# Will this change to a Trainium2 kernel pass its check?

The kernel runs 3 model parts in a row (qwen306, citri, f5) on the 8 cores of one Trainium2 chip. It is written with Tile and Bass and kept as a source tree under src/, which a build step joins into one file. The check builds it, runs it in the instruction-level simulator with the race detector on, and compares the outputs with a reference. The source before the change passes.

## The change

~~~diff
--- a/src/citri/mix.py
+++ b/src/citri/mix.py
@@ -37,12 +37,9 @@
     m = s.dve(k.nc.vector.tensor_copy(k.t["h"][:, :, n : n + 1], k.consts.span(f"b_a{b}").unsqueeze(2)))
     s.ends_at(m, k.t["h"])
     return m
-def centred(k, s):
+def centred(k, s, own):
     nc, t, c, ar, n = k.nc, k.t, k.consts, k.arena, COLS[0]
     xc, tap = t["xc0"], c.where["taps0"][1]
-    own = own_columns(k, s)
-    k.late.project(s, "gate", 1, 4)
-    k.late.silu(s, 1, 4)
     s.pe.need(own)
     wide = lambda i: c.cols16[:, tap + i : tap + i + 1].to_broadcast([128, 128])
     m = chain(s, ar.bank(2)[:, 0:n], [(wide(j * CT + i), xc[:, i, j : j + n]) for i in range(CT) for j in range(TAPS)])
@@ -76,18 +73,21 @@
         if b == 0:
             layer_scale(k, s)
             cond = f5.silu_cond(k, s)
+            own = own_columns(k, s)
+            k.late.project(s, "gate", 1, 4)
+            rows = late.rows(k, s, 0, 64, 7)
+            k.late.silu(s, 1, 4)
         else:
             k.late.project(s, "up", 1, 2)
-            rows = late.rows(k, s, 0, 64, 1)
         sq, h = [], []
         gain = c.span(f"g_a{b}").unsqueeze(2)
-        for g, cen in enumerate(joined(k, s) if b else centred(k, s)):
+        for g, cen in enumerate(joined(k, s) if b else centred(k, s, own)):
             s.act.need(cen)
             sq.append(s.act(nc.scalar.activation(part("sq", g), part("cen", g), ACT.Square)))
             s.dve.need(cen)
             h.append(s.dve(nc.vector.tensor_tensor(out=part("h", g), in0=part("cen", g), in1=gain[:, 3 * g : 3 * g + 3].to_broadcast([128, 3, n]), op=ALU.mult)))
-        if b:
-            rows()
+        if b == 0:
+            copied = rows()
         up = []
         items = [k.stream.use(s, f"cup{b}{g}") for g in range(3)]
         def project(g, tiles, k0=0, k1=CT):
@@ -118,7 +118,7 @@
         if b:
             k.late.project(s, "gate", 2, 7)
         else:
-            s.pe.need(spreaded)
+            s.pe.need(spreaded, copied)
             ahead = [conv(k, s, 1, AHEAD[g], lambda i: t["xc0"][:, i, 2:], g) for g in range(2)]
             s.ends_at(ahead[1], t["dg1"], t["xc0"])
             mod = f5.modulate(k, s, ar.bank(AHEAD[1])[:, 384:390], cond)
@@ -184,6 +184,7 @@
                 k.late.silu(s, 2, 7)
         s.ends_at(m, ar.psum[0], ar.psum[2], *([t["yb"]] if b else []))
         if b:
+            s.sp.need(y[-1])
             residual(k, s)
         else:
             s.ends_at(kept, ar.psum[3])
--- a/src/citri/plan.py
+++ b/src/citri/plan.py
@@ -38,7 +38,7 @@
     "y1T": (21824, [P, 6, 88], BF16),
 }
 IN_RING = {"y1all": (114688, [P, 8, 768], BF16)}
-PLACES = {"cup10": WORK + 36864, "cup11": WORK + 43008, "cup12": 40960, "cdown10": 47104, "cse1": 57344, "cdown11": 114688, "cdown12": 120832}
+PLACES = {"cup10": WORK + 36864, "cup11": WORK + 43008, "cup12": 57344, "cdown10": 114688, "cdown11": 120832, "cdown12": 6144, "cse1": 12288}
 def loads(ins):
     def cut(k):
         return lambda t: t[:, 0:3072].rearrange("p (k n) -> p k n", k=k)
@@ -54,5 +54,5 @@
             (lambda t: t[0:96, 576:1344], ins[f"citri_w_ex{b}"][:, :]),
         ]
     up0, up1, up2, down0, down1, down2, se = block(1)
-    return list(block(0)), [up1, up0, up2, down0, se, down1, down2]
+    return list(block(0)), [up1, up0, up2, down0, down1, down2, se]
 
--- a/src/f5/plan.py
+++ b/src/f5/plan.py
@@ -50,8 +50,8 @@
     **{f"y2all{i}": (36864 + 4096 * i, [64, 8, WIDE], BF16) for i in range(PARTS)},
 }
 PLACES = {
-    "fqkv": 0, "fup1": 6144, "fup0": 14336, "fwo0": 57344, "fwo1": 65536,
-    "fup2": 73728, "fup3": 81920, "fdown0": 40960, "fdown1": 90112, "fdown2": 98304, "fdown3": 106496,
+    "fqkv": 0, "fup0": 15360, "fup1": 23552, "fwo0": 31744, "fwo1": 57344, "fup2": 65536, "fup3": 73728,
+    "fdown0": 81920, "fdown1": 90112, "fdown2": 98304, "fdown3": 106496,
 }
 def loads(ins):
     def cut(k, a=0, b=None):
@@ -63,5 +63,5 @@
     wo = [(f"fwo{j}", 4096, [(cut(4), rows(ins["f5_w_o"][512 * j : 512 * (j + 1), :]))]) for j in range(2)]
     up = [(f"fup{j}", 4096, [(cut(8), rows(ins["f5_w_up"][:, 512 * j : 512 * (j + 1)]))]) for j in range(4)]
     down = [(f"fdown{j}", 4096, [(cut(4), rows(ins["f5_w_down"][512 * j : 512 * (j + 1), :]))]) for j in range(4)]
-    return mod, [qkv, *up[:2], *wo, *up[2:], *down]
+    return mod, [qkv, up[0], *wo, *up[1:], *down]
 
--- a/src/qwen306/late.py
+++ b/src/qwen306/late.py
@@ -71,6 +71,7 @@
             m = s.act(nc.scalar.copy(q[f"y0all{i}"][lo:hi, 0], wide[lo:hi, c0:c1]))
             s.ends_at(m, q[f"y0all{i}"])
         s.ends_at(m, k.arena.psum[bank // 2])
+        return m
     return take
 def finish(k):
     nc, q = k.nc, k.q
--- a/src/qwen306/plan.py
+++ b/src/qwen306/plan.py
@@ -52,7 +52,7 @@
     "rb": (30720, [P, 128], F32),
     "y0T": (31232, [P, 8, 128], BF16),
 }
-IN_RING = {f"y0all{i}": (at, [P, 8, c1 - c0], BF16) for i, (at, (c0, c1)) in enumerate(zip((22528, 28672, 34816), PIECES))}
+IN_RING = {f"y0all{i}": (at, [P, 8, c1 - c0], BF16) for i, (at, (c0, c1)) in enumerate(zip((40960, 47104, 53248), PIECES))}
 FIRST = [f"w{w}" for w, _, _ in QKV] + [f"wo{j}" for j in range(4)]
 def loads(ins):
     def cut(k):
--- a/src/schedule.py
+++ b/src/schedule.py
@@ -42,7 +42,7 @@
     vectors(k)
     with exchange(k, q["mixRB"][:], q["mixRA"][:], sems=2) as x:
         Woven(k).run()
-        k.stream.fill("cup01")
+        k.stream.fill("cup02")
         own_x(k)
         for sem, half in enumerate("BA"):
             x.all_to_all([tuple(q[f"mix{side}{half}"][:].rearrange("p r h t -> p r (h t)") for side in "RS")], "R p S f -> S p R f", sem=sem)
@@ -52,23 +52,25 @@
     with exchange(k, q["partR0"][:], q["partR1"][:], k.t["eA"][:], sems=3) as x:
         qmlp.partner_pass(k, x)
         qmlp.finish(k)
-        k.stream.fill("cdown10")
+        k.stream.fill("cup10")
         halo.gather(k, x, 2)
 def citri(k):
     t, f = k.t, k.f
     mod = (f["mod"][:].rearrange("p (r f) -> p r f", r=8), f["modS"][:], "R p f -> S p R f")
-    with exchange(k, t["parts"][:], mod[0], sems=2) as x:
+    y0 = qwen_output.rows(k, 0, 64)
+    with exchange(k, t["parts"][:], mod[0], *(out[:, 1:] for out, _ in y0), sems=3) as x:
         block(k, 0)
-        k.stream.fill("cse1")
+        k.stream.fill("cup12")
         sums(k, x)
         x.all_gather(mod, sem=1)
-    gate(k, 0, "fup1")
+        x.to_zero(y0, sem=2)
+    gate(k, 0, "fqkv")
     entry = [(f["hA"][:].rearrange("p r k t -> p r (k t)"), f["hS"][:].rearrange("p k t -> p (k t)"), "R p f -> S p R f"), (f["rsA"][:], f["rsS"][:], "R p f -> S p R f")]
-    y0 = qwen_output.rows(k, 0, 64)
-    with exchange(k, t["parts"][:], *(out for out, _, _ in entry), *(out[:, 1:] for out, _ in y0), sems=4) as x:
+    with exchange(k, t["parts"][:], *(out for out, _, _ in entry), sems=3) as x:
         block(k, 1)
+        k.stream.fill("fup0")
+        qwen_output.store(k, "A")
         sums(k, x)
-        x.to_zero(y0, sem=3)
         gate(k, 1, None, lambda s: setup.prepare(k, s), lambda s, i, ready: setup.mean(k, s, i, ready))
         f5_attention.centre(k)
         x.gather_each(entry[0], sem=1)
@@ -87,11 +89,9 @@
     outs = [out[:, 1:] for out, _ in (*parts, *rows)]
     with exchange(k, *outs, stream="out", sems=PARTS + 1) as x:
         x.enter_zero(*outs)
-        x.to_zero(rows, sem=PARTS, entered=True)
         f5_mlp.mlp(k)
-        qwen_output.store(k, "A")
+        x.to_zero(rows, *([part] for part in parts), entered=True)
         citri_output.store(k)
         qwen_output.store(k, "B")
-        x.to_zero(*([part] for part in parts), entered=True)
     f5_output.store(k)
 
~~~

## Review

The diff moves own_columns, project and late.rows in src/citri/mix.py into the b == 0 branch, and shifts ring places in three plan files. Which order of instructions and needs do block 0 and block 1 of src/citri/mix.py have around these hunks?

~~~text
$ cat -n src/citri/mix.py | sed -n '20,99p'
20	def three(bank, n):
21	    return bank[:, 0 : 3 * n].rearrange("p (k n) -> p k n", k=3)
22	def conv(k, s, b, bank, x, g):
23	    n, dg = COLS[b], k.t[f"dg{b}"]
24	    for i in range(3 * g, 3 * g + 3):
25	        m = chain(s, cols(k.arena.bank(bank), i % 3, n), [(dg[:, j * CT + i, :], x(i)[:, j : j + n]) for j in range(TAPS)])
26	    return s.pe(m)
27	def layer_scale(k, s):
28	    nc, t, c = k.nc, k.t, k.consts
29	    for b in (0, 1):
30	        m = s.dve(nc.vector.tensor_scalar(out=t["lsh"][:, b, :], in0=c.span(f"ls{b}"), scalar1=0.5, scalar2=None, op0=ALU.mult))
31	    s.dve.need(m)
32	    for b in (0, 1):
33	        m = s.dve(nc.vector.tensor_tensor(out=t["lsb"][:, b, :], in0=t["lsh"][:, b, :], in1=c.span(f"b_down{b}"), op=ALU.mult))
34	    s.ends_at(m, t["lsh"], t["lsb"])
35	def last_column(k, s, b):
36	    n = COLS[b]
37	    m = s.dve(k.nc.vector.tensor_copy(k.t["h"][:, :, n : n + 1], k.consts.span(f"b_a{b}").unsqueeze(2)))
38	    s.ends_at(m, k.t["h"])
39	    return m
40	def centred(k, s):
41	    nc, t, c, ar, n = k.nc, k.t, k.consts, k.arena, COLS[0]
42	    xc, tap = t["xc0"], c.where["taps0"][1]
43	    own = own_columns(k, s)
44	    k.late.project(s, "gate", 1, 4)
45	    k.late.silu(s, 1, 4)
46	    s.pe.need(own)
47	    wide = lambda i: c.cols16[:, tap + i : tap + i + 1].to_broadcast([128, 128])
48	    m = chain(s, ar.bank(2)[:, 0:n], [(wide(j * CT + i), xc[:, i, j : j + n]) for i in range(CT) for j in range(TAPS)])
49	    s.act.need(s.pe(m))
50	    m = s.act(nc.scalar.activation(t["mean"][:, 0:n], ar.bank(2)[:, 0:n], ACT.Copy, scale=-1.0 / C))
51	    s.dve.need(m)
52	    last_column(k, s, 0)
53	    for g in range(2):
54	        done = conv(k, s, 0, g, lambda i: xc[:, i, :], g)
55	        s.dve.need(done)
56	        cen = s.dve(nc.vector.tensor_tensor(out=t["cen"][:, 3 * g : 3 * g + 3, 0:n], in0=three(ar.bank(g), n), in1=t["mean"][:, 0:n].unsqueeze(1).to_broadcast([128, 3, n]), op=ALU.add))
57	        yield cen
58	    s.ends_at(done, t["dg0"], c.cols16)
59	    s.ends_at(cen, ar.psum[0], t["mean"])
60	def joined(k, s):
61	    nc, t, n = k.nc, k.t, COLS[1]
62	    for g in range(2):
63	        bank = three(k.arena.bank(AHEAD[g]), n)
64	        for i in range(3 * g, 3 * g + 3):
65	            m = s.dve(nc.vector.scalar_tensor_tensor(out=t["cen"][:, i, 0:n], in0=bank[:, i % 3, :], scalar=t["g1"][:, i : i + 1], in1=t[f"cx{g}"][:, i % 3, :], op0=ALU.mult, op1=ALU.add))
66	        cen = t["cen"][:, 3 * g : 3 * g + 3, 0:n]
67	        s.dve.need(m)
68	        m = s.dve(nc.vector.scalar_tensor_tensor(out=cen, in0=k.arena.bank(0)[:, 0:n].unsqueeze(1).to_broadcast([128, 3, n]), scalar=-BACK, in1=cen, op0=ALU.mult, op1=ALU.add))
69	        yield m
70	    s.ends_at(m, t["cx0"], t["cx1"], k.arena.psum[0])
71	def block(k, b):
72	    nc, t, c, ar = k.nc, k.t, k.consts, k.arena
73	    n = COLS[b]
74	    part = lambda name, g: t[name][:, 3 * g : 3 * g + 3, 0:n]
75	    with Section(k, f"citri_mix{b}") as s:
76	        if b == 0:
77	            layer_scale(k, s)
78	            cond = f5.silu_cond(k, s)
79	        else:
80	            k.late.project(s, "up", 1, 2)
81	            rows = late.rows(k, s, 0, 64, 1)
82	        sq, h = [], []
83	        gain = c.span(f"g_a{b}").unsqueeze(2)
84	        for g, cen in enumerate(joined(k, s) if b else centred(k, s)):
85	            s.act.need(cen)
86	            sq.append(s.act(nc.scalar.activation(part("sq", g), part("cen", g), ACT.Square)))
87	            s.dve.need(cen)
88	            h.append(s.dve(nc.vector.tensor_tensor(out=part("h", g), in0=part("cen", g), in1=gain[:, 3 * g : 3 * g + 3].to_broadcast([128, 3, n]), op=ALU.mult)))
89	        if b:
90	            rows()
91	        up = []
92	        items = [k.stream.use(s, f"cup{b}{g}") for g in range(3)]
93	        def project(g, tiles, k0=0, k1=CT):
94	            s.pe.need(items[g][1])
95	            for i in tiles:
96	                pairs = [(cols(blocks(items[g][0].t, CT)[:, kk, :], i), t["h"][:, kk, 0 : n + 1]) for kk in range(k0, k1)]
97	                m = chain(s, cols(ar.bank(4 + g), i, n + 1), pairs, [h[kk // 3] for kk in range(k0, k1)], first=not k0, more=k1 < CT)
98	            return m
99	        for k0 in (0, 3):
~~~

Those lines show block 0 computing banks 0 to 2 and the up products in banks 4 to 6, with rows() after the h products in block 1, which the diff moves to block 0; the conv step of the diff lies further down. Following late.rows(k, s, 0, 64, 7) of the diff: which banks, tiles and waits do rows, project and silu use in src/qwen306/late.py?

~~~text
$ cat -n src/qwen306/late.py | sed -n '1,80p'
1	from concourse import mybir
2	from src.common.mm import blocks, chain, cols, turn_blocks
3	from src.common.order import Section
4	from src.qwen306.config import EARLY, HT, KT, LATE, PIECES
5	ALU, ACT = mybir.AluOpType, mybir.ActivationFunctionType
6	N = 2 * LATE
7	class Late:
8	    def __init__(self, k):
9	        self.k, self.marks = k, {}
10	    def mark(self, s, key, mark):
11	        self.marks[key] = s, mark
12	        return mark
13	    def need(self, s, lane, *keys):
14	        lane.need(*(m for of, m in map(self.marks.get, keys) if of is s))
15	    def four(self, bank):
16	        return self.k.arena.bank(bank)[:, 0 : 4 * N]
17	    def sil(self, g):
18	        return self.k.q[f"silL{g % 2}"]
19	    def project(self, s, name, g, bank):
20	        k, h = self.k, self.k.q["h2L"]
21	        item, loaded = k.stream.use(s, f"{name}{g}")
22	        s.pe.need(loaded)
23	        for i in range(4):
24	            m = chain(s, cols(k.arena.bank(bank), i, N), [(cols(blocks(item.t, KT)[:, kk, :], i), h[:, :, kk, :]) for kk in range(KT)])
25	        m = self.mark(s, (name, g), s.pe(m))
26	        k.stream.free(s, f"{name}{g}", m)
27	        s.ends_at(m, h)
28	        return m
29	    def silu(self, s, g, bank):
30	        nc, sil = self.k.nc, self.sil(g)
31	        self.need(s, s.act, ("gate", g))
32	        m = s.act(nc.scalar.activation(sil[:], self.four(bank), ACT.Tanh, scale=0.5))
33	        s.dve.need(m)
34	        m = self.mark(s, ("silu", g), s.dve(nc.vector.scalar_tensor_tensor(out=sil[:], in0=sil[:], scalar=1.0, in1=self.four(bank), op0=ALU.add, op1=ALU.mult)))
35	        s.ends_at(m, sil, self.k.arena.psum[bank // 2])
36	        return m
37	    def product(self, s, g, bank):
38	        hid = self.k.q["hidL"]
39	        self.need(s, s.dve, ("up", g), ("silu", g))
40	        m = s.dve(self.k.nc.vector.scalar_tensor_tensor(out=hid[:, 4 * g : 4 * g + 4, :].rearrange("p k n -> p (k n)"), in0=self.sil(g)[:], scalar=0.5, in1=self.four(bank), op0=ALU.mult, op1=ALU.mult))
41	        s.ends_at(m, hid, self.sil(g), self.k.arena.psum[bank // 2])
42	        return m
43	    def down(self, s, half, bank):
44	        k, hid = self.k, self.k.q["hidL"]
45	        items = [k.stream.use(s, f"down{j}")[0].t for j in range(HT // 4)]
46	        for i in range(4):
47	            pairs = [(cols(blocks(items[kk // 4], 4)[:, kk % 4, :], 4 * half + i), hid[:, kk, :]) for kk in range(HT)]
48	            m = chain(s, cols(k.arena.bank(bank), i, N), pairs)
49	        m = self.mark(s, ("down", half), s.pe(m))
50	        for j in range(HT // 4):
51	            k.stream.free(s, f"down{j}", m)
52	        s.ends_at(m, hid)
53	    def take(self, s, half, bank):
54	        nc, q, four = self.k.nc, self.k.q, slice(4 * half, 4 * half + 4)
55	        acc = self.four(bank).rearrange("p (k n) -> p k n", k=4)
56	        self.need(s, s.act, ("down", half))
57	        m = s.act(nc.scalar.copy(q["partSL"][:, four, :], acc[:, :, LATE:N]))
58	        s.ends_at(m, q["partSL"])
59	        s.dve.need(m)
60	        m = s.dve(nc.vector.tensor_tensor(out=q["xL"][:, four, :], in0=acc[:, :, 0:LATE], in1=q["xL"][:, four, :], op=ALU.add))
61	        s.ends_at(m, q["xL"], self.k.arena.psum[bank // 2])
62	def rows(k, s, lo, hi, bank, ready=None):
63	    nc, q = k.nc, k.q
64	    s.pe.need(ready)
65	    wide = k.arena.bank16(bank)
66	    done = s.pe(turn_blocks(s, wide, [q["y0T"][:, kk, 0:hi] for kk in range(KT)]))
67	    s.ends_at(done, q["y0T"], k.consts.ident)
68	    def take():
69	        s.act.need(done)
70	        for i, (c0, c1) in enumerate(PIECES):
71	            m = s.act(nc.scalar.copy(q[f"y0all{i}"][lo:hi, 0], wide[lo:hi, c0:c1]))
72	            s.ends_at(m, q[f"y0all{i}"])
73	        s.ends_at(m, k.arena.psum[bank // 2])
74	    return take
75	def finish(k):
76	    nc, q = k.nc, k.q
77	    with Section(k, "qwen_late") as s:
78	        m = s.dve(nc.vector.tensor_tensor(out=q["y0T"][:, :, EARLY:128], in0=q["xL"][:], in1=q["partRL"][:], op=ALU.add))
79	        s.ends_at(m, q["xL"], q["partRL"])
80	        rows(k, s, 64, 128, 6, m)()
~~~

The same lines of src/citri/mix.py stop at line 99, so the order after the up products is still unread. Following the hunk of the diff at need(spreaded, copied): which banks do conv, modulate and gate use from line 99 on, and what releases bank 7?

~~~text
$ cat -n src/citri/mix.py | sed -n '99,178p'
99	        for k0 in (0, 3):
100	            for g in range(3):
101	                project(g, (0,), k0, k0 + 3)
102	        rest = rstd_diagonal(k, s, [t["sq"][:, i, :] for i in range(CT)], [sq[i // 3] for i in range(CT)], n, BACK, EPS, 3, t["rs"], t["diag"])
103	        next(rest)
104	        for g in range(2):
105	            up.append(s.pe(project(g, range(1, 4))))
106	        def bias(g):
107	            s.dve.need(up[g])
108	            added = ar.bank(4 + g)[:, 0 : 4 * n + 4].rearrange("p (k n) -> p k n", k=4)[:, :, n]
109	            return s.dve(nc.vector.tensor_tensor(out=t["bias"][:, 4 * g : 4 * g + 4], in0=added, in1=c.span(f"b_up{b}")[:, 4 * g : 4 * g + 4], op=ALU.add))
110	        biased = [bias(0)]
111	        rstd, m = spread(k, s, t["diag"], n, 3, next(rest))
112	        s.dve.need(m)
113	        spreaded = s.dve(nc.vector.tensor_copy(t["rstd"][:, 0:n], rstd))
114	        s.ends_at(spreaded, ar.psum[1])
115	        up.append(s.pe(project(2, range(1, 4))))
116	        for j in range(3):
117	            k.stream.free(s, f"cup{b}{j}", up[j])
118	        if b:
119	            k.late.project(s, "gate", 2, 7)
120	        else:
121	            s.pe.need(spreaded)
122	            ahead = [conv(k, s, 1, AHEAD[g], lambda i: t["xc0"][:, i, 2:], g) for g in range(2)]
123	            s.ends_at(ahead[1], t["dg1"], t["xc0"])
124	            mod = f5.modulate(k, s, ar.bank(AHEAD[1])[:, 384:390], cond)
125	        gelu, summed = [], []
126	        pre = [t[f"pre{g}"][:, :, 0:n] if g < 2 else t["cen"][:, 0:4, 0:n] for g in range(3)]
127	        for g in range(3):
128	            if g:
129	                biased.append(bias(g))
130	            s.dve.need(up[g], spreaded, h[1], sq[1])
131	            m = s.dve(nc.vector.tensor_tensor(out=pre[g], in0=ar.bank(4 + g)[:, 0 : 4 * n + 4].rearrange("p (k n) -> p k n", k=4)[:, :, 0:n], in1=t["rstd"][:, 0:n].unsqueeze(1).to_broadcast([128, 4, n]), op=ALU.mult))
132	            s.act.need(m, biased[g])
133	            for i in range(4 * g, 4 * g + 4):
134	                out = nc.scalar.activation(t["hid"][:, i, 0:n], pre[g][:, i % 4, :], ACT.Gelu_apprx_tanh, bias=t["bias"][:, i : i + 1])
135	            gelu.append(s.act(out))
136	        s.ends_at(m, t["rstd"], ar.psum[3])
137	        s.ends_at(gelu[1], t["pre0"], t["pre1"])
138	        s.ends_at(gelu[2], t["bias"], t["cen"])
139	        for g in range(3):
140	            four = slice(4 * g, 4 * g + 4)
141	            s.dve.need(gelu[g])
142	            for e, at in enumerate((slice(A_AT[b], A_AT[b] + 64), slice(B_AT[b], B_AT[b] + 16))):
143	                m = s.dve(nc.vector.tensor_reduce(out=t["sums"][:, four, e], in_=t["hid"][:, four, at], axis=AX.X, op=ALU.add))
144	            s.dve.need(m)
145	            summed.append(s.dve(nc.vector.tensor_copy(t["hid"][:, four, n : n + 2], t["sums"][:, four, :])))
146	        s.ends_at(summed[2], t["sums"])
147	        downs = [k.stream.use(s, f"cdown{b}{j}") for j in range(3)]
148	        w = lambda kk, i: cols(blocks(downs[kk // 4][0].t, 4)[:, kk % 4, :], i)
149	        first, pooled = ar.bank(0)[:, 0 : 3 * n + 6], ar.bank(4)[:, 0:6]
150	        def add(acc, i, g, c0, last):
151	            for kk in range(4 * g, 4 * g + 4):
152	                m = nc.tensor.matmul(acc, w(kk, i), t["hid"][:, kk, c0 : n + 2], start=False, stop=last and kk == HT - 1)
153	            return m
154	        y = []
155	        for g in range(3):
156	            s.pe.need(summed[g], downs[g][1])
157	            for acc in (first, pooled) if g == 0 else ():
158	                nc.tensor.matmul(acc, ar.warm[:, 0:128], ar.warm[:, 0 : acc.shape[1]], start=True, stop=False)
159	            for i in range(3):
160	                m = add(cols(first, i, n + 2), i, g, 0, i == 2)
161	            y = [s.pe(m)] * 3 if g == 2 else []
162	            for i in range(3):
163	                m = add(cols(pooled, i, 2), i + 3, g, n, i == 2)
164	        pool = s.pe(m)
165	        for i in range(3, CT - 1):
166	            y.append(s.pe(chain(s, y_of(k, b, i), [(w(kk, i), t["hid"][:, kk, 0:n]) for kk in range(HT)])))
167	        if b == 0:
168	            kept = after(k, s, ahead, mod)
169	        s.dve.need(pool)
170	        for h0, acc in enumerate((first.rearrange("p (i e) -> p i e", i=3)[:, :, n : n + 2], pooled.rearrange("p (i e) -> p i e", i=3))):
171	            m = s.dve(nc.vector.tensor_reduce(out=t["part"][:, 3 * h0 : 3 * h0 + 3], in_=acc, axis=AX.X, op=ALU.add))
172	        s.ends_at(m, t["part"])
173	        s.pe.need(m)
174	        s.act.need(m)
175	        y.append(s.pe(chain(s, y_of(k, b, CT - 1), [(w(kk, CT - 1), t["hid"][:, kk, 0:n]) for kk in range(HT)])))
176	        for i in range(CT):
177	            s.act.need(y[i])
178	            out = t["yb"][:, i, 0:n] if b else t[f"y16{i // 3}"][:, i % 3, 0:n]
~~~

src/qwen306/late.py 62 to 74 show rows() writing its bank (7 in the diff) on s.pe, a PE mark that ends y0T, then copies on s.act that end each y0all and the bank's pair; conv in block 0 follows need(spreaded, copied). Hazards: bank 7, bytes 40960 on in the ring, and fill order. Following the src/schedule.py hunks: in what order do fills, exchanges, stores and sections run?

~~~text
$ cat -n src/schedule.py | sed -n '18,97p'
18	from src.qwen306 import plan as qplan
19	from src.qwen306.attention import Woven
20	from src.qwen306.oproj import own_x
21	from src.qwen306.start import start, vectors
22	def plans(k):
23	    plan = k.arena.plan
24	    k.q = plan(qplan.TABLE, "q") | plan(qplan.IN_RING, "q", 0)
25	    k.t = plan(cplan.TABLE, "c") | plan(cplan.IN_RING, "c", 0)
26	    k.f = plan(fplan.TABLE, "f") | plan(fplan.KEPT, "f", KEEP)
27	    blocks, (mod, rest) = cplan.loads(k.ins), fplan.loads(k.ins)
28	    k.stream.plan([*qplan.loads(k.ins), *blocks[0], *mod], long=qplan.FIRST)
29	    k.stream.plan(blocks[1], cplan.PLACES)
30	    k.stream.plan(rest, fplan.PLACES)
31	    k.late = late.Late(k)
32	def run(k):
33	    plans(k)
34	    qwen(k)
35	    citri(k)
36	    f5(k)
37	def qwen(k):
38	    q = k.q
39	    start(k)
40	    k.rank(POOL)
41	    k.stream.fill("down0")
42	    vectors(k)
43	    with exchange(k, q["mixRB"][:], q["mixRA"][:], sems=2) as x:
44	        Woven(k).run()
45	        k.stream.fill("cup01")
46	        own_x(k)
47	        for sem, half in enumerate("BA"):
48	            x.all_to_all([tuple(q[f"mix{side}{half}"][:].rearrange("p r h t -> p r (h t)") for side in "RS")], "R p S f -> S p R f", sem=sem)
49	    k.rank(DVE)
50	    k.rank(SP)
51	    qmlp.own_pass(k)
52	    with exchange(k, q["partR0"][:], q["partR1"][:], k.t["eA"][:], sems=3) as x:
53	        qmlp.partner_pass(k, x)
54	        qmlp.finish(k)
55	        k.stream.fill("cdown10")
56	        halo.gather(k, x, 2)
57	def citri(k):
58	    t, f = k.t, k.f
59	    mod = (f["mod"][:].rearrange("p (r f) -> p r f", r=8), f["modS"][:], "R p f -> S p R f")
60	    with exchange(k, t["parts"][:], mod[0], sems=2) as x:
61	        block(k, 0)
62	        k.stream.fill("cse1")
63	        sums(k, x)
64	        x.all_gather(mod, sem=1)
65	    gate(k, 0, "fup1")
66	    entry = [(f["hA"][:].rearrange("p r k t -> p r (k t)"), f["hS"][:].rearrange("p k t -> p (k t)"), "R p f -> S p R f"), (f["rsA"][:], f["rsS"][:], "R p f -> S p R f")]
67	    y0 = qwen_output.rows(k, 0, 64)
68	    with exchange(k, t["parts"][:], *(out for out, _, _ in entry), *(out[:, 1:] for out, _ in y0), sems=4) as x:
69	        block(k, 1)
70	        sums(k, x)
71	        x.to_zero(y0, sem=3)
72	        gate(k, 1, None, lambda s: setup.prepare(k, s), lambda s, i, ready: setup.mean(k, s, i, ready))
73	        f5_attention.centre(k)
74	        x.gather_each(entry[0], sem=1)
75	        f5_attention.norm(k, lambda s: citri_output.own_rows(k, s))
76	        x.gather_each(entry[1], sem=2, wait=True)
77	def f5(k):
78	    f, q, rows = k.f, k.q, citri_output.rows(k)
79	    with exchange(k, f["mA"][:], q["partRL"][:], *(out[:, 1:] for out, _ in rows), sems=3) as x:
80	        x.to_partner((q["partRL"][:], q["partSL"][:]), sem=1)
81	        x.to_zero(rows, sem=2)
82	        f5_attention.qkv(k)
83	        f5_attention.attention(k)
84	        x.all_to_all([(f["mA"][:], f["mS"][:])], "R p S t -> S p R t")
85	    late.finish(k)
86	    parts, rows = [(f[f"y2all{i}"][:], f[f"y2all{i}"][:, 0]) for i in range(PARTS)], qwen_output.rows(k, 64, 128)
87	    outs = [out[:, 1:] for out, _ in (*parts, *rows)]
88	    with exchange(k, *outs, stream="out", sems=PARTS + 1) as x:
89	        x.enter_zero(*outs)
90	        x.to_zero(rows, sem=PARTS, entered=True)
91	        f5_mlp.mlp(k)
92	        qwen_output.store(k, "A")
93	        citri_output.store(k)
94	        qwen_output.store(k, "B")
95	        x.to_zero(*([part] for part in parts), entered=True)
96	    f5_output.store(k)
~~~

The rows() lines name y0all, whose ring offset the diff moves to 40960, and the plan hunks move eleven or more weights. Following PLACES and IN_RING of the diff: which offsets does src/ give for ring tenants, and where are fill, use and free defined?

~~~text
$ grep -rnE 'PLACES|IN_RING|^PIECES|^(EARLY|LATE|WORK|AHEAD|RING|PARTS|WIDE)\b|def (fill|use|free|ends_at|need|to_zero|enter_zero|all_gather|exchange|store|residual|own_columns|enter|gather_each|y_of|after)\b' src
src/citri/mix.py:17:def y_of(k, b, i):
src/citri/mix.py:195:def after(k, s, ahead, mod):
src/citri/mix.py:202:def residual(k, s):
src/citri/config.py:4:WIDE = 96
src/citri/config.py:10:AHEAD = (3, 7)
src/citri/output.py:18:def store(k):
src/citri/plan.py:40:IN_RING = {"y1all": (114688, [P, 8, 768], BF16)}
src/citri/plan.py:41:PLACES = {"cup10": WORK + 36864, "cup11": WORK + 43008, "cup12": 40960, "cdown10": 47104, "cse1": 57344, "cdown11": 114688, "cdown12": 120832}
src/citri/halo.py:19:def own_columns(k, s):
src/schedule.py:24:    k.q = plan(qplan.TABLE, "q") | plan(qplan.IN_RING, "q", 0)
src/schedule.py:25:    k.t = plan(cplan.TABLE, "c") | plan(cplan.IN_RING, "c", 0)
src/schedule.py:29:    k.stream.plan(blocks[1], cplan.PLACES)
src/schedule.py:30:    k.stream.plan(rest, fplan.PLACES)
src/qwen306/config.py:10:EARLY, LATE = 80, 48
src/qwen306/config.py:13:PIECES = (0, 384), (384, 768), (768, 1024)
src/qwen306/output.py:5:def store(k, half):
src/qwen306/plan.py:55:IN_RING = {f"y0all{i}": (at, [P, 8, c1 - c0], BF16) for i, (at, (c0, c1)) in enumerate(zip((22528, 28672, 34816), PIECES))}
src/qwen306/attention.py:6:EARLY = 3
src/qwen306/late.py:13:    def need(self, s, lane, *keys):
src/common/arena.py:4:RING = 126 * 1024
src/common/arena.py:6:WORK = KEEP + 8192
src/common/stream.py:26:    def fill(self, last):
src/common/stream.py:50:    def use(self, s, name):
src/common/stream.py:54:    def free(self, s, name, mark):
src/common/order.py:12:    def need(self, *marks):
src/common/order.py:35:    def ends_at(self, mark, *tensors):
src/common/exchange.py:6:def exchange(k, *outs, stream=None, sems=1):
src/common/exchange.py:15:    def all_gather(self, *moves, sem=0):
src/common/exchange.py:18:    def gather_each(self, *moves, sem=0, wait=False):
src/common/exchange.py:38:    def enter_zero(self, *outs):
src/common/exchange.py:42:    def to_zero(self, *moves, sem=0, after=None, entered=False):
src/f5/config.py:7:PARTS, WIDE = 4, 256
src/f5/output.py:3:def store(k):
src/f5/plan.py:52:PLACES = {
~~~

Those lines show the offsets before the change, RING as 129024 and AHEAD as (3, 7), so with the diff conv in block 0 takes bank 7 after need(spreaded, copied); y0all starts at 40960 in the diff. Following the fill and use definitions that the grep pointed to: what does a fill wait on before it overwrites a ring span, and how is a placed load ordered behind the span's earlier tenants?

~~~text
$ cat -n src/common/stream.py | sed -n '1,64p'
1	from src.common.arena import BF16, P, RING
2	from src.common.order import Section
3	SEMS = 12
4	SHORT = 1024
5	class Item:
6	    def __init__(self, name, cols, parts, long):
7	        self.name, self.cols, self.parts, self.long = name, cols, parts, long
8	        self.at = self.t = self.sem = self.mark = self.section = self.freed = None
9	class Stream:
10	    def __init__(self, kit):
11	        self.kit = kit
12	        self.sems = [kit.tc.alloc_semaphore(f"ring{i}") for i in range(SEMS)]
13	        self.items, self.order, self.issued, self.head = {}, [], 0, 0
14	    def plan(self, loads, elsewhere={}, long=()):
15	        for name, cols, parts in loads:
16	            self.items[name] = item = Item(name, cols, parts, name in long)
17	            item.at, item.sem = elsewhere.get(name), self.sems[len(self.order) % SEMS]
18	            if item.at is None:
19	                item.at = self.head if self.head + 2 * cols <= RING else 0
20	                self.head = item.at + (2 * cols + 31) // 32 * 32
21	            item.t = self.kit.arena.at(f"w_{name}", [P, cols], BF16, item.at)
22	            self.order.append(item)
23	    def overwritten(self, item):
24	        end = item.at + 2 * item.cols
25	        return [o for o in self.order[: self.order.index(item)] if o.at < end and item.at < o.at + 2 * o.cols]
26	    def fill(self, last):
27	        with Section(self.kit, f"stream_{last}") as s:
28	            self.pump(s, last)
29	    def pump(self, s, last, engine=None):
30	        while self.issued < len(self.order):
31	            item = self.order[self.issued]
32	            self.issued += 1
33	            for before in self.overwritten(item):
34	                assert before.freed, f"{item.name} would overwrite {before.name}, still in use"
35	                if before.freed[0] is s:
36	                    s.sp.need(before.freed[1])
37	            for out, src in self.pieces(item):
38	                item.mark = s.dma(item.sem, out, src, engine)
39	            item.section = s
40	            s.ends_at(item.mark, item.t)
41	            if item.name == last:
42	                return item
43	    def pieces(self, item):
44	        for view, src in item.parts:
45	            out = view(item.t)
46	            n = out.shape[-1]
47	            halves = [(0, n // 2), (n // 2, n)] if 2 * n > SHORT and not item.long else [(0, n)]
48	            for c0, c1 in halves:
49	                yield out[..., c0:c1], src[..., c0:c1]
50	    def use(self, s, name):
51	        item = self.items[name]
52	        assert item.section is not None, f"{name} is not loaded yet"
53	        return item, (item.mark if item.section is s else None)
54	    def free(self, s, name, mark):
55	        self.items[name].freed = (s, mark)
56	        s.ends_at(mark, self.items[name].t)
~~~

The earlier grep places to_zero, enter_zero and exchange in src/common/exchange.py, and the src/schedule.py hunks show the diff dropping sem=PARTS for rows and giving y0 sem 2. Following to_zero: which semaphore does each move take, who waits on it, and what orders the peers' entry before a remote write?

~~~text
$ cat -n src/common/exchange.py | sed -n '1,75p'
1	from contextlib import contextmanager
2	from concourse import mybir
3	from concourse.replica_groups import CoreAddress, get_dma_mask_from_physical, logical_to_physical_core_id
4	ALL = [list(range(8))]
5	@contextmanager
6	def exchange(k, *outs, stream=None, sems=1):
7	    with k.tc.collective(replica_groups=ALL, shared_outs=list(outs), sems=sems, stream=stream, alternate_barrier_sems=True) as cc:
8	        yield Group(k, cc)
9	class Group:
10	    def __init__(self, k, cc):
11	        self.k, self.cc = k, cc
12	    def all_to_all(self, pairs, pattern, sem=0):
13	        inc = sum(self.cc.remote_dma_broadcast_einops(out, src, remote_sem=self.cc.sems[sem], rearrange=pattern) for out, src in pairs)
14	        self.cc.wait_inc(self.cc.sems[sem], inc, acquire=[out for out, _ in pairs])
15	    def all_gather(self, *moves, sem=0):
16	        inc = sum(self.cc.remote_dma_broadcast_einops(out, src, remote_sem=self.cc.sems[sem], repeat=pattern) for out, src, pattern in moves)
17	        self.cc.wait_inc(self.cc.sems[sem], inc, acquire=[out for out, _, _ in moves])
18	    def gather_each(self, *moves, sem=0, wait=False):
19	        for got, (out, src, pattern) in zip(self.cc.sems[sem:], moves):
20	            inc = self.cc.remote_dma_broadcast_einops(out, src, remote_sem=got, repeat=pattern)
21	            self.cc.wait_inc(got, inc, acquire=[out], block_collective=wait and out is moves[-1][0])
22	    def arms(self):
23	        for arm in self.k.tc.SwitchCoreId([mybir.EngineType.Pool]):
24	            rank, me = arm.logical % 8, arm.pa.phys
25	            def route(to, frm=me, arm=arm, rank=rank):
26	                phys = logical_to_physical_core_id(arm.logical - rank + to, arm.node_id_4)
27	                at = CoreAddress.from_physical(phys)
28	                return dict(pid=at.pnc, routing_id=at.rid, dma_engine_mask=get_dma_mask_from_physical(frm, phys))
29	            yield arm, rank, route
30	    def to_partner(self, *moves, sem=0):
31	        for _, rank, route in self.arms():
32	            way = route(rank ^ 1)
33	            for got, (out, src) in zip(self.cc.sems[sem:], moves):
34	                self.cc.remote_dma(out, src, remote_sem=got, **way)
35	            inc = way["dma_engine_mask"].bit_count()
36	        for got, (out, _) in zip(self.cc.sems[sem:], moves):
37	            self.cc.wait_inc(got, inc, acquire=[out])
38	    def enter_zero(self, *outs):
39	        for _, rank, _ in self.arms():
40	            if not rank:
41	                self.cc.wait_entry_barrier(synchronizes=list(outs))
42	    def to_zero(self, *moves, sem=0, after=None, entered=False):
43	        for arm, rank, route in self.arms():
44	            if not rank and not entered:
45	                self.cc.wait_entry_barrier(synchronizes=[out[:, 1:] for move in moves for out, _ in move])
46	            for got, move in zip(self.cc.sems[sem:], moves):
47	                if rank:
48	                    way = route(0)
49	                    sent = {} if after is None else dict(local_sem=self.cc.sems[after])
50	                    for out, src in move:
51	                        self.cc.remote_dma(out[:, rank], src, remote_sem=got, **way, **sent)
52	                    if sent:
53	                        self.cc.wait_inc(sent["local_sem"], len(move) * way["dma_engine_mask"].bit_count(), acquire_for_writing=[src for _, src in move], block_collective=True)
54	                else:
55	                    peers = [logical_to_physical_core_id(arm.logical + r, arm.node_id_4) for r in range(1, 8)]
56	                    inc = sum(route(0, frm=p)["dma_engine_mask"].bit_count() for p in peers)
57	                    self.cc.wait_inc(got, inc * len(move), acquire=[out[:, 1:] for out, _ in move])
~~~

The f5 and citri tables and the qwen weights before them are unread. Following IN_RING and loads of src/qwen306/plan.py in the diff: in which order do gate, up and down weights enter the ring?

~~~text
$ cat -n src/qwen306/plan.py | sed -n '8,80p'
8	    "ropeB": (24576, [P, 8, 2, 128], BF16),
9	    "cos": (32768, [P, 8, 64], BF16),
10	    "sin": (33792, [P, 8, 64], BF16),
11	    "gain": (35840, [P, 256], BF16),
12	    "ga16": (36352, [P, 8], BF16),
13	    "ga": (36384, [P, 8], F32),
14	    "qk": (36864, [P, 2, 384], BF16),
15	    "t1": (38400, [P, 2, 384], BF16),
16	    "t2": (39936, [P, 2, 384], BF16),
17	    "rop": (41472, [P, 2, 384], BF16),
18	    "junkx0": (43008, [P, 1024], BF16),
19	    "junkx1": (16384, [P, 1024], BF16),
20	    "junk": (28672, [P, 2, 384], BF16),
21	    "stat": (45056, [P, 128], F32),
22	    "qkT": (45568, [P, 3, 1024], BF16),
23	    "V": (30208, [P, 8, 130], BF16),
24	    "mix": (34816, [P, 2, 256], BF16),
25	    "peak": (36416, [P, 16], F32),
26	    "rinv": (36480, [P, 16], F32),
27	    **{f"prob{i}": (4096 * i, [P, 2, 1024], BF16) for i in range(2)},
28	    "probT": (8192, [P, 2, 2048], BF16),
29	    "wsq": (53760, [P, 2048], BF16),
30	    "wsk": (64000, [P, 1024], BF16),
31	    "wsv": (18432, [P, 1024], BF16),
32	    **{f"mix{side}{half}": (at, [P, 8, 2, 64], BF16)
33	       for side, half, at in (("S", "A", 53760), ("S", "B", 55808), ("R", "A", 57856), ("R", "B", 59904))},
34	    "xo": (61952, [P, 1024], BF16),
35	    "xoT": (64000, [P, 8, 128], BF16),
36	    "x2T": (0, [P, 8, 128], F32),
37	    "sqT": (16384, [P, 8, 128], BF16),
38	    "h2T": (18432, [P, 8, 128], BF16),
39	    "hidO": (20480, [P, 12, EARLY], BF16),
40	    "hidP": (4096, [P, 12, EARLY], BF16),
41	    "h2P": (8576, [P, 8, EARLY], BF16),
42	    "h2S": (14720, [P, 8, EARLY], BF16),
43	    **{f"part{side}{i}": (at + 960 * i, [P, (6, 2)[i], EARLY], BF16) for side, at in (("S", 10624), ("R", 70144)) for i in range(2)},
44	    "sil": (36864, [P, 2, 4 * EARLY], F32),
45	    "h2L": (22880, [P, 2, 8, LATE], BF16),
46	    "hidL": (24416, [P, 12, 2 * LATE], BF16),
47	    "silL0": (26720, [P, 8 * LATE], F32),
48	    "silL1": (28256, [P, 8 * LATE], F32),
49	    "xL": (6656, [P, 8, LATE], F32),
50	    "partSL": (49152, [P, 8, LATE], BF16),
51	    "partRL": (50688, [P, 8, LATE], BF16),
52	    "rb": (30720, [P, 128], F32),
53	    "y0T": (31232, [P, 8, 128], BF16),
54	}
55	IN_RING = {f"y0all{i}": (at, [P, 8, c1 - c0], BF16) for i, (at, (c0, c1)) in enumerate(zip((22528, 28672, 34816), PIECES))}
56	FIRST = [f"w{w}" for w, _, _ in QKV] + [f"wo{j}" for j in range(4)]
57	def loads(ins):
58	    def cut(k):
59	        return lambda t: t[:].rearrange("p (k n) -> p k n", k=k)
60	    def rows(w):
61	        return w.rearrange("(k p) n -> p k n", p=P)
62	    out = [(f"w{w}", 8 * n, [(cut(8), ins[f"qwen306_w_{w}"].rearrange("(p k) n -> p k n", k=8))]) for w, _, n in QKV]
63	    for j in range(4):
64	        out.append((f"wo{j}", 4096, [(cut(4), rows(ins["qwen306_w_o"][512 * j : 512 * (j + 1), :]))]))
65	    for j in range(GROUPS):
66	        for w in ("gate", "up"):
67	            out.append((f"{w}{j}", 4096, [(cut(8), rows(ins[f"qwen306_w_{w}"][:, 512 * j : 512 * (j + 1)]))]))
68	    for j in range(GROUPS):
69	        out.append((f"down{j}", 4096, [(cut(4), rows(ins["qwen306_w_down"][512 * j : 512 * (j + 1), :]))]))
70	    return out
~~~

stream.py lines 29 to 42 show pump asserting that each overlapped earlier item was freed, needing its mark in the same section, and running to the end of the order unless it meets the named item. The diff reorders both orders. Which names do all fill and pump calls in src/ pass, and which sections free the overlapped weights?

~~~text
$ grep -rnE 'pump\(|stream\.(fill|free)|late\.(project|product|down|take|silu|rows)\(|y0all|cse\{|"(cse|fmod|fwo|fup|fdown|fqkv)' src
src/citri/mix.py:44:    k.late.project(s, "gate", 1, 4)
src/citri/mix.py:45:    k.late.silu(s, 1, 4)
src/citri/mix.py:80:            k.late.project(s, "up", 1, 2)
src/citri/mix.py:81:            rows = late.rows(k, s, 0, 64, 1)
src/citri/mix.py:117:            k.stream.free(s, f"cup{b}{j}", up[j])
src/citri/mix.py:119:            k.late.project(s, "gate", 2, 7)
src/citri/mix.py:183:                k.late.product(s, 1, 2)
src/citri/mix.py:184:                k.late.silu(s, 2, 7)
src/citri/mix.py:191:            k.stream.free(s, f"cdown{b}{j}", y[-1])
src/citri/gate.py:42:            k.stream.pump(s, fill)
src/citri/gate.py:47:        w, _ = k.stream.use(s, f"cse{b}")
src/citri/gate.py:77:        k.stream.free(s, f"cse{b}", last)
src/citri/plan.py:41:PLACES = {"cup10": WORK + 36864, "cup11": WORK + 43008, "cup12": 40960, "cdown10": 47104, "cse1": 57344, "cdown11": 114688, "cdown12": 120832}
src/citri/plan.py:52:        yield f"cse{b}", 1344, [
src/schedule.py:41:    k.stream.fill("down0")
src/schedule.py:45:        k.stream.fill("cup01")
src/schedule.py:55:        k.stream.fill("cdown10")
src/schedule.py:62:        k.stream.fill("cse1")
src/schedule.py:65:    gate(k, 0, "fup1")
src/qwen306/output.py:4:    return [(y[lo:hi], y[lo:hi, 0]) for y in (k.q[f"y0all{i}"] for i in range(len(PIECES)))]
src/qwen306/output.py:9:            y = k.q[f"y0all{i}"]
src/qwen306/start.py:11:        k.stream.pump(s, "wq")
src/qwen306/start.py:12:        k.stream.pump(s, "wv", nc.scalar)
src/qwen306/start.py:26:    k.stream.fill("wo3")
src/qwen306/mlp.py:47:            k.stream.pump(s, fill)
src/qwen306/mlp.py:81:            last, prod = gate_up(k, s, q["h2T"], q["hidO"], [h[kk // 4] for kk in range(KT)], False, f5_tables(k, s), late, "fmod1")
src/qwen306/mlp.py:121:        late.project(s, "gate", 0, 4)
src/qwen306/mlp.py:122:        late.project(s, "up", 0, 5)
src/qwen306/mlp.py:124:        late.silu(s, 0, 4)
src/qwen306/mlp.py:125:        late.product(s, 0, 5)
src/qwen306/plan.py:55:IN_RING = {f"y0all{i}": (at, [P, 8, c1 - c0], BF16) for i, (at, (c0, c1)) in enumerate(zip((22528, 28672, 34816), PIECES))}
src/qwen306/late.py:26:        k.stream.free(s, f"{name}{g}", m)
src/qwen306/late.py:51:            k.stream.free(s, f"down{j}", m)
src/qwen306/late.py:71:            m = s.act(nc.scalar.copy(q[f"y0all{i}"][lo:hi, 0], wide[lo:hi, c0:c1]))
src/qwen306/late.py:72:            s.ends_at(m, q[f"y0all{i}"])
src/qwen306/qkv.py:153:            self.k.stream.free(s, f"w{name}", self.pe_q[7])
src/qwen306/oproj.py:45:        k.stream.free(s, f"wo{j}", heads)
src/common/stream.py:28:            self.pump(s, last)
src/common/stream.py:29:    def pump(self, s, last, engine=None):
src/f5/mlp.py:23:    wo = [k.stream.use(s, f"fwo{j}") for j in range(2)]
(64 lines in all)
~~~

Those lines show qkv.py 153 freeing the q, k and v weights, mlp.py 121 to 125 consuming gate0 and up0, and mix.py 117, 191 and gate.py 77 freeing the citri weights; all but one of the lines for src/f5/mlp.py and the rest of src/f5 were cut off. New fup1 and fwo0 reach from 23552 to 39936. Which lines of src/f5 pump, use and free weights, fmod included?

~~~text
$ grep -rnE 'stream\.|pump\(|late\.|fmod|y2all|fup|fwo|fdown|fqkv' src/f5
src/f5/output.py:7:            nc.sync.dma_start(out=out[:, WIDE * part : WIDE * part + WIDE].rearrange("(r t) d -> t r d", t=64), in_=f[f"y2all{part}"][:])
src/f5/mlp.py:23:    wo = [k.stream.use(s, f"fwo{j}") for j in range(2)]
src/f5/mlp.py:35:                k.stream.pump(s, "fdown3")
src/f5/mlp.py:43:        k.stream.free(s, f"fwo{j}", last)
src/f5/mlp.py:67:    items = [k.stream.use(s, f"fup{g}") for g in range(4)]
src/f5/mlp.py:107:        k.stream.free(s, f"fup{g}", done[g])
src/f5/mlp.py:114:    downs = [k.stream.use(s, f"fdown{j}") for j in range(4)]
src/f5/mlp.py:125:        m = s.act(nc.scalar.copy(f[f"y2all{part}"][:, 0], rows))
src/f5/mlp.py:126:        s.ends_at(m, f[f"y2all{part}"], ar.psum[0], ar.psum[3])
src/f5/mlp.py:146:        k.stream.free(s, f"fdown{j}", last)
src/f5/setup.py:40:    w = [k.stream.use(s, f"fmod{j}") for j in range(2)]
src/f5/setup.py:46:        k.stream.free(s, f"fmod{j}", last)
src/f5/setup.py:63:    item, loaded = k.stream.use(s, "fqkv")
src/f5/setup.py:77:    item = k.stream.use(s, "fqkv")[0]
src/f5/plan.py:50:    **{f"y2all{i}": (36864 + 4096 * i, [64, 8, WIDE], BF16) for i in range(PARTS)},
src/f5/plan.py:53:    "fqkv": 0, "fup1": 6144, "fup0": 14336, "fwo0": 57344, "fwo1": 65536,
src/f5/plan.py:54:    "fup2": 73728, "fup3": 81920, "fdown0": 40960, "fdown1": 90112, "fdown2": 98304, "fdown3": 106496,
src/f5/plan.py:61:    mod = [(f"fmod{j}", 3072, [(cut(4), rows(ins["f5_w_mod"][512 * j : 512 * (j + 1), :]))]) for j in range(2)]
src/f5/plan.py:62:    qkv = ("fqkv", 3072, [(cut(8, 128 * j, 128 * (j + 1)), rows(ins[f"f5_w_{n}"])) for j, n in enumerate("qkv")])
src/f5/plan.py:63:    wo = [(f"fwo{j}", 4096, [(cut(4), rows(ins["f5_w_o"][512 * j : 512 * (j + 1), :]))]) for j in range(2)]
src/f5/plan.py:64:    up = [(f"fup{j}", 4096, [(cut(8), rows(ins["f5_w_up"][:, 512 * j : 512 * (j + 1)]))]) for j in range(4)]
src/f5/plan.py:65:    down = [(f"fdown{j}", 4096, [(cut(4), rows(ins["f5_w_down"][512 * j : 512 * (j + 1), :]))]) for j in range(4)]
src/f5/attention.py:17:        k.late.project(s, "up", 2, 4)
src/f5/attention.py:21:        k.late.product(s, 2, 4)
src/f5/attention.py:34:            k.late.down(s, half, bank)
src/f5/attention.py:35:            k.late.take(s, half, bank)
src/f5/attention.py:41:    item, loaded = k.stream.use(s, "fqkv")
src/f5/attention.py:65:    k.stream.pump(s, "fdown0")
src/f5/attention.py:67:    k.stream.free(s, "fqkv", ready[2])
~~~

Those lines show fmod freed at setup.py 46, fdown0 pumped at attention.py 65 after up2's project at line 17 in file order, and mod loads of 3072 columns. Following need and ends_at, placed by the grep in order.py, and s.dma, used by pump: how are marks kept, and how is one ring semaphore shared by two loads?

~~~text
$ cat -n src/common/order.py | sed -n '1,80p'
1	from typing import NamedTuple
2	class Mark(NamedTuple):
3	    lane: object
4	    n: int
5	class Lane:
6	    def __init__(self, engine, sem):
7	        self.engine, self.sem, self.n, self.seen = engine, sem, 0, {}
8	    def __call__(self, inst):
9	        inst.then_inc(self.sem, 1)
10	        self.n += 1
11	        return Mark(self, self.n)
12	    def need(self, *marks):
13	        for m in marks:
14	            if m is not None and self.seen.get(m.lane, 0) < m.n:
15	                self.engine.wait_ge(m.lane.sem, m.n)
16	                self.seen[m.lane] = m.n
17	class Section:
18	    def __init__(self, kit, name):
19	        self.kit, self.name, nc = kit, name, kit.nc
20	        self.pe = Lane(nc.tensor, kit.sems["pe"])
21	        self.act = Lane(nc.scalar, kit.sems["act"])
22	        self.dve = Lane(nc.vector, kit.sems["dve"])
23	        self.pool = Lane(nc.gpsimd, kit.sems["pool"])
24	        self.sp = Lane(nc.sync, kit.sems["sp"])
25	        self.dmas, self.ends, self.done = {}, {}, {}
26	    def __enter__(self):
27	        self.guard = self.kit.tc.tile_critical(name=self.name, done=self.done)
28	        self.guard.__enter__()
29	        return self
30	    def dma(self, sem, out, in_, engine=None):
31	        lane = self.dmas.setdefault(id(sem), Lane(None, sem))
32	        (engine or self.kit.nc.sync).dma_start(out=out, in_=in_).then_inc(sem, 16)
33	        lane.n += 16
34	        return Mark(lane, lane.n)
35	    def ends_at(self, mark, *tensors):
36	        for t in tensors:
37	            self.ends[id(t)] = (t, mark)
38	    def __exit__(self, *exc):
39	        if exc[0] is None:
40	            for t, mark in self.ends.values():
41	                self.done.setdefault((mark.lane.sem, mark.n), []).append(t[:])
42	            for lane in (self.pe, self.act, self.dve, self.pool, self.sp, *self.dmas.values()):
43	                if lane.n:
44	                    self.done.setdefault((lane.sem, lane.n), [])
45	        return self.guard.__exit__(*exc)
~~~

order.py lines 35 to 42 show the last ends_at per tile winning and marks closing at section exit, so bank pair 3 ends at kept; each pump in the diff spans fewer than 12 loads. The y0 wait is now last in its exchange on index 2, which the next exchange uses again. How does the library order the reuse of sems across collectives?

~~~text
$ grep -rnE 'block_collective|alternate_barrier_sems|def wait_entry_barrier|def wait_inc|shared_outs|entry_barrier\(|exit_barrier|collective_sem' lib/concourse
(library or docs, not printed)
~~~

How sems are reused across collectives was not settled, so y0's index 2 stays open. The body of residual and of qwen306/output.py store are unread too. Does the changed kernel pass the check?

## Verdict

1. The change moves the y0 transpose into block 0 on bank 7, permutes weight places and load order, sends y0 one exchange earlier and merges the last sends.
2. Bank 7: mix.py 81 and 90 used bank 1 in block 1. Now PE writes bank 7 and ACT copies it (late.py 66 to 71). AHEAD is (3, 7), and conv follows need(spreaded, copied). Up products use banks 4 to 6. In order.py 37 the last ends_at wins, so pair 3 ends at kept. Closed.
3. y0all spans 40960 to 57344. gate0 and up0 lay there (8192 for q, k, v plus four wo of 8192 gives 40960) and are used at mlp.py 121 and 122. New fwo0 ends at 31744 + 8192 = 39936; fwo1 starts at 57344. Closed.
4. pump asserts freed. cup12 replaces gate1, freed in block 0; cdown10, cdown11, cdown12 and cse1 replace block 0 weights (mix.py 117, 191); fup0 starts at 15360, past cse1's end 12288 + 2688 = 14976. fdown0 replaces up2, which old fup3 already overwrote earlier in order. Closed.
5. to_zero takes sems from 0: rows on 0, parts on 1 to PARTS, within PARTS + 1. Closed.
6. y0's wait on index 2 against later exchanges is open, likely ordered by the library. residual's added need only adds a wait behind earlier PE work; its body is unread, likely harmless.
7. The heaviest risk is point 6; likely it passes.

Forecast: passes.

## The check

~~~text
tile_stack_qwen306_citri_f5.py: 34 modules, 2117 lines
Relative error of output 0 in the simulator: 3.166e-03
Relative error of output 1 in the simulator: 3.677e-03
Relative error of output 2 in the simulator: 4.510e-03
1 passed
~~~

## What the pass rests on

The check answered that the changed kernel passes, with relative errors up to 4.510e-03. The need on copied is the guard of bank 7 between the ACT copies and conv, unless spreaded already follows later ACT work. Following rstd_diagonal and spread at mix.py 102 and 111: where are they defined and which engines do they use?

~~~text
$ grep -rnE 'def (rstd_diagonal|spread|turn_blocks|chain)\b|s\.act\(|s\.dve\(|s\.(act|dve|pe)\.need' src/common
src/common/mm.py:1:def chain(s, acc, pairs, ready=None, first=True, more=False):
src/common/mm.py:4:            s.pe.need(ready[i])
src/common/mm.py:11:def turn_blocks(s, bank, sources):
src/common/norm.py:6:        s.pe.need(ready[i * len(ready) // len(tiles)] if ready else None)
src/common/norm.py:9:def rstd_diagonal(k, s, squares, ready, n, back, eps, bank, rs, diag, idle=0, spare=None):
src/common/norm.py:13:        s.pe.need(ready[i])
src/common/norm.py:17:    s.dve.need(m)
src/common/norm.py:19:    m = s.dve(nc.vector.tensor_scalar(out=rs[0:n, :], in0=sums[0:n, :], scalar1=back, scalar2=eps, op0=ALU.mult, op1=ALU.add))
src/common/norm.py:24:    s.dve.need(m)
src/common/norm.py:25:    m = s.dve(nc.vector.tensor_scalar(out=diag[0:n, 0:n], in0=c.ident32[0:n, 0:n], scalar1=rs[0:n, :], scalar2=None, op0=ALU.mult))
src/common/norm.py:28:def spread(k, s, diag, n, bank, ready):
src/common/norm.py:30:    s.pe.need(ready)
src/common/consts.py:23:            filled = s.dve(nc.vector.memset(t[:], value))
src/common/consts.py:29:        s.dve.need(m)
src/common/consts.py:30:        s.ends_at(s.dve(nc.vector.tensor_copy(self.ident32[:], self.ident[:])), self.ident32)
src/common/consts.py:47:        s.pe.need(*ready)
src/common/consts.py:50:        s.dve.need(done)
src/common/consts.py:51:        mark = s.dve(nc.vector.tensor_copy(self.cols[page][:, 0:n], t))
src/common/consts.py:53:            s.dve.need(mark)
src/common/consts.py:54:            mark = s.dve(nc.vector.tensor_copy(self.cols16[:, 0:n], self.cols[1][:, 0:n]))
src/common/attend.py:13:        self.s.pe.need(*ready)
src/common/attend.py:20:        s.pe.need(self.exp[2 * t], self.exp[2 * t + 1])
src/common/attend.py:23:            s.pe.need(*(self.back[o][b // 4] for o in (t - 1, t - 2) if o in self.back and len(self.back[o]) > b // 4))
src/common/attend.py:43:        s.pe.need(self.out.get(t - 2), *self.back[t], *(self.spare() if t == 1 else ()))
src/common/attend.py:46:                s.pe.need(*self.free(kt))
src/common/attend.py:55:        s.pe.need(self.scaled[t])
src/common/attend.py:56:        s.act.need(s.pe(turn_blocks(s, acc, [mix[:, 0:128], mix[:, 128:256]])))
src/common/softmax.py:4:    s.dve.need(written)
src/common/softmax.py:5:    m = s.dve(k.nc.vector.tensor_reduce(out=peak, in_=scores, axis=AX.X, op=ALU.max, negate=True))
src/common/softmax.py:6:    s.act.need(m, p_free)
src/common/softmax.py:7:    return s.act(k.nc.scalar.activation(p, scores, ACT.Exp, bias=peak))
src/common/softmax.py:10:    s.dve.need(*ready)
src/common/softmax.py:11:    m = s.dve(nc.vector.reciprocal(out=rinv, in_=values[:, :, n]))
src/common/softmax.py:12:    s.dve.need(m)
src/common/softmax.py:13:    return s.dve(nc.vector.tensor_tensor(out=out, in0=values[:, :, 0:n], in1=rinv.unsqueeze(2).to_broadcast([128, 2, n]), op=ALU.mult))
~~~

The grep answered with lines of src/common/norm.py: rstd_diagonal and spread name s.pe and s.dve marks there, and no s.act mark was printed for that file. Lines 20 to 24 lie between the marks. Do they put any ACT work into the path to spreaded, which would order conv behind the copies without copied?

~~~text
$ cat -n src/common/norm.py | sed -n '1,40p'
1	from concourse import mybir
2	from src.common.warm import warm
3	ALU = mybir.AluOpType
4	def mean_over_width(k, s, acc, tiles, ready):
5	    for i, t in enumerate(tiles):
6	        s.pe.need(ready[i * len(ready) // len(tiles)] if ready else None)
7	        m = k.nc.tensor.matmul(acc, k.consts.ones[:], t, start=i == 0, stop=i == len(tiles) - 1)
8	    return s.pe(m)
9	def rstd_diagonal(k, s, squares, ready, n, back, eps, bank, rs, diag, idle=0, spare=None):
10	    nc, c = k.nc, k.consts
11	    sums = k.arena.bank(bank)[0 : squares[0].shape[1], 0:1]
12	    for i, t in enumerate(squares):
13	        s.pe.need(ready[i])
14	        m = nc.tensor.matmul(sums, t, c.ones[:, 0:1], start=i == 0, stop=i == len(squares) - 1)
15	    m = s.pe(m)
16	    s.ends_at(m, c.ones)
17	    s.dve.need(m)
18	    warm(k, s, idle, spare)
19	    m = s.dve(nc.vector.tensor_scalar(out=rs[0:n, :], in0=sums[0:n, :], scalar1=back, scalar2=eps, op0=ALU.mult, op1=ALU.add))
20	    s.pool.need(m)
21	    m = s.pool(nc.gpsimd.tensor_tensor(out=rs[0:n, :], in0=rs[0:n, :], in1=c.minus_half[0:n, :], op=ALU.pow))
22	    s.ends_at(m, c.minus_half)
23	    yield m
24	    s.dve.need(m)
25	    m = s.dve(nc.vector.tensor_scalar(out=diag[0:n, 0:n], in0=c.ident32[0:n, 0:n], scalar1=rs[0:n, :], scalar2=None, op0=ALU.mult))
26	    s.ends_at(m, rs, c.ident32)
27	    yield m
28	def spread(k, s, diag, n, bank, ready):
29	    wide = k.arena.bank(bank)[:, 0:n]
30	    s.pe.need(ready)
31	    m = s.pe(k.nc.tensor.matmul(wide, k.consts.ones32[0:n, :], diag[0:n, 0:n], start=True, stop=True))
32	    s.ends_at(m, diag, k.consts.ones32, k.arena.psum[bank // 2])
33	    return wide, m
34	def spread_rstd(k, s, squares, ready, n, back, eps, bank, rs, diag, idle=0, spare=None):
35	    _, m = rstd_diagonal(k, s, squares, ready, n, back, eps, bank, rs, diag, idle, spare)
36	    return spread(k, s, diag, n, bank, m)
~~~

The read answered no: norm.py 13 to 26 run on PE, DVE and Pool, and the ACT marks they need come from the squares of mix.py, recorded before rows() queues its copies. So the need on copied seems to be what orders conv in bank 7 behind those copies. Does the kernel fail when copied is dropped from that need?

In block 0 late.rows leaves the y0 transpose in bank 7 and ACT copies it into the y0all tiles. conv then writes bank AHEAD[1], which is 7, on PE. The need on copied holds PE until the last of these copies. The need on spreaded covers PE, Pool, DVE and the squares, which stand ahead of the copies on ACT. Without copied, conv and the copies have no order, so the race detector should report ACT's reads of bank 7 against PE's writes.

~~~diff
--- a/src/citri/mix.py
+++ b/src/citri/mix.py
@@ -118,7 +118,7 @@
         if b:
             k.late.project(s, "gate", 2, 7)
         else:
-            s.pe.need(spreaded, copied)
+            s.pe.need(spreaded)
             ahead = [conv(k, s, 1, AHEAD[g], lambda i: t["xc0"][:, i, 2:], g) for g in range(2)]
             s.ends_at(ahead[1], t["dg1"], t["xc0"])
             mod = f5.modulate(k, s, ar.bank(AHEAD[1])[:, 384:390], cond)
~~~

The build should succeed and the simulator run should stop with a RaceCondition between an ACT copy at src/qwen306/late.py line 71 and a PE matmul of conv in bank 7, in section citri_mix0.

~~~text
tile_stack_qwen306_citri_f5.py: 34 modules, 2117 lines
E   concourse.bass_interp.WorkerRaceCondition: Worker process crashed during simulation: 1 (exit code 1), 2 (exit code 1), 3 (exit code 1), 4 (exit code 1), 5 (exit code 1), 6 (exit code 1), 7 (exit code 1), 8 (exit code 1)
E   Worker 1 raised bass_rust.PsumBankConflict: PSUM bank conflict (core 0): PE WRITE(pair3) and the earlier Activation READ(pair3) both use PSUM bank 7, partitions 0-31, and nothing orders them: the earlier instruction is Activation instruction #136 and engine PE is only synchronized with Activation instructions through #133. Two engines may not access one 2048-byte PSUM bank within the same 32-partition quadrant at the same time, reads included and whether or not their bytes overlap (here partitions 0-63 on Activation and 0-127 on PE): the bank is one single-ported RAM per partition and the hardware does not arbitrate. On trn2 the NEFF runs to completion and NRT reports TRAINIUM_NC_ERROR_TYPE_PSUM_COLLISION (NRT_EXEC_COMPLETED_WITH_ERR, code 1004), a colliding read can return corrupted data and a colliding Activation or DVE write is mostly dropped; measured for every pairing of a PE write, an Activation read or write and a DVE read or write in one block, clean across quadrants and across banks. Order the two with a semaphore wait, or put them on different banks. (neuron-cc's schedu
E   Prior Instruction I-4942 : ACT TensorCopy out=[dt.bfloat16@timed_kernel/q_y0all2_175_set:[[2048, 64], [1, 256]]] in=[dt.bfloat16@pair3_set+1792:[[2048, 64], [1, 256]]]  update:S[lane_act]++1 layer=timed_kernel
E   Current Instruction I-5053 :  PE Matmult out=[dt.float32@pair3_set+512:[[1024, 128], [1, 88]]] in=[dt.bfloat16@timed_kernel/c_xc0_178_set+290:[[576, 128], [1, 88]], dt.bfloat16@timed_kernel/c_dg1_177_set+384:[[3840, 128], [1, 128]]] start_tensor_calc=True stop_tensor_calc=False tile_size=(128, 128) tile_position=(0, 0)  layer=timed_kernel
E   Prior READ AP: PhysicalAccessPattern(ap=[[2048, 64], [1, 256]], offset=1792, dtype=dt.bfloat16, dynamic_ap_info=None, memref='pair3', memsetref='pair3_set', shape_register=None, bass_ap=None)
E   Current WRITE AP: PhysicalAccessPattern(ap=[[1024, 128], [1, 88]], offset=512, dtype=dt.float32, dynamic_ap_info=None, memref='pair3', memsetref='pair3_set', shape_register=None, bass_ap=None)
E   Prior Instruction Traceback:
E     File "test_sim_stack_qwen306_citri_f5.py", line 1161, in test_tile_stack_qwen306_citri_f5
E       _rtest()
E     File "test_sim_stack_qwen306_citri_f5.py", line 867, in test_tile_stack_qwen306_citri_f5
E       _ret = tile_stack_qwen306_citri_f5_kernel(tc, ins, outs)
E     File "src/main.py:12, in tile_stack_qwen306_citri_f5_kernel
E       schedule__run(common_kit__Kit(tc, ins, outs, stack))
E     File "src/schedule.py:35, in schedule__run
E       schedule__citri(k)
E     File "src/schedule.py:62, in schedule__citri
E       citri_mix__block(k, 0)
E     File "src/citri/mix.py:90, in citri_mix__block
E       copied = rows()
E     File "src/qwen306/late.py:71, in take
E       m = s.act(nc.scalar.copy(q[f"y0all{i}"][lo:hi, 0], wide[lo:hi, c0:c1]))
E   Current Instruction Traceback:
E     File "test_sim_stack_qwen306_citri_f5.py", line 1161, in test_tile_stack_qwen306_citri_f5
E       _rtest()
E     File "test_sim_stack_qwen306_citri_f5.py", line 867, in test_tile_stack_qwen306_citri_f5
E       _ret = tile_stack_qwen306_citri_f5_kernel(tc, ins, outs)
E     File "src/main.py:12, in tile_stack_qwen306_citri_f5_kernel
E       schedule__run(common_kit__Kit(tc, ins, outs, stack))
E     File "src/schedule.py:35, in schedule__run
E       schedule__citri(k)
E     File "src/schedule.py:62, in schedule__citri
E       citri_mix__block(k, 0)
E     File "src/citri/mix.py:122, in citri_mix__block
E       ahead = [citri_mix__conv(k, s, 1, citri_config__AHEAD[g], lambda i: t["xc0"][:, i, 2:], g) for g in range(2)]
E     File "src/citri/mix.py:25, in citri_mix__conv
E       m = common_mm__chain(s, common_mm__cols(k.arena.bank(bank), i % 3, n), [(dg[:, j * citri_config__CT + i, :], x(i)[:, j : j + n]) for j in range(citri_config__TAPS)])
E     File "src/common/mm.py:5, in common_mm__chain
E       m = s.kit.nc.tensor.matmul(acc, lhs, rhs, start=first and i == 0, stop=not more and i == len(pairs) - 1)
E   (The other workers' errors are in this exception's `raised`, and on stderr.)
1 failed
~~~

## Why

In block 0 of src/citri/mix.py, late.rows() now puts the y0 transpose into bank 7, and three ACT copies take it into the y0all tiles. conv then writes bank 7 on PE, and need(spreaded, copied) makes PE wait for the last copy; so written, the check passed. With copied dropped, the run stopped with PsumBankConflict between the copy at late.py line 71 and a conv matmul: PE was synchronized with ACT through instruction 133, while that copy was 136. This isolates the one need; the new weight places, load order and semaphore indices were not tested separately.

Before the change, with the transpose in bank 1 in block 1, conv passed behind need(spreaded) alone; with it in bank 7 in block 0, spreaded alone failed and spreaded with copied held.

Read before the verdict: src/citri/mix.py:20-99, src/qwen306/late.py:1-80, src/citri/mix.py:99-178, src/schedule.py:18-97, src/common/stream.py:1-64, src/common/exchange.py:1-75, src/qwen306/plan.py:8-80, src/common/order.py:1-80.
